# Will this change to a Trainium2 kernel pass its check?

The kernel runs 3 model parts in a row (swinl, fnetl, tinyllama) on the 8 cores of one Trainium2 chip. It is written with Tile and Bass and kept as a source tree under src/, which a build step joins into one file. The check builds it, runs it in the instruction-level simulator with the race detector on, and compares the outputs with a reference. The source before the change passes.

## The change

~~~diff
--- a/src/schedule.py
+++ b/src/schedule.py
@@ -20,7 +20,7 @@
     done = {}
     with tc.tile_critical(name="stack", done=done):
         body(k)
-        arrived = {"y0ng": ("y0ng", "y0ng_own"), "xg": ("xg0", "xg1"), "y1g": ("y1c_0", "y1c_1", "y1r", "y1r_own"), "y2g": [f"y2g_{n}" for n in range(4)]}
+        arrived = {"y0ng": ("y0ng", "y0ng_own"), "xg": ("xg0", "xg1"), "y1g": ("y1c_0", "y1c_1", "y1r", "y1r_own"), **{f"y2g{n}": (f"y2g_{n}",) for n in range(4)}}
         k.close(done, {t: [k.at[m] for m in marks] for t, marks in arrived.items()})
     stores(k, outs)
 def stores(k, outs):
@@ -29,17 +29,18 @@
         (y0[640:, :].rearrange("(g p) c -> p g c", p=128), t["xg"][:]),
         (y0[:640, :].rearrange("(g p) c -> p g c", p=128), t["y0ng"][:]),
         (y1.rearrange("(a p) c -> p a c", p=128), t["y1g"][:]),
-        (y2[:, :], t["y2g"][32:, :]),
+        *((y2[:, 512 * n : 512 * n + 512], t[f"y2g{n}"][32:, :]) for n in range(4)),
     ):
         k.nc.sync.dma_start(out=out, in_=rows, cond=k.rank == 0)
 def body(k):
     nc, t = k.nc, k.t
     for loads in (swinl_loads.stream(k), fnetl_loads.stream(k), tiny_loads.stream_gate_up(k), tiny_loads.stream_down(k)):
         k.stream.add(loads)
+    nc.scalar.preload_act_table(ACT.Exp)
     swinl_loads.small(k)
     k.stream.until("w_v")
     k.rank = nc.sync.partition_id()
-    nc.scalar.preload_act_table(ACT.Exp)
+    swinl_loads.small_late(k)
     consts.first(k)
     k.pe.wait(k.at["ident"])
     warm(k, 46, 7, t["ident"], 128)
@@ -63,10 +64,10 @@
     k.stream.until("sin_d0", k.at["mix2"])
     oproj.begin(k)
     mix.transpose(k, 0, 7)
+    mix.transpose(k, 1, 4)
     oproj.add(k, 0)
-    mix.transpose(k, 1, 4)
+    mix.transpose(k, 2, 5)
     oproj.add(k, 1)
-    mix.transpose(k, 2, 7)
     oproj.add(k, 2)
     ln_in.more_columns(k)
     tables.spread(k, (2, 3, 5, 6))
@@ -76,11 +77,10 @@
     ln_mid.normalize(k)
     ln_mid.transposed(k)
     ln_mid.send(k, "c")
-    k.stream.until("sin_d1", k.at["h2c"])
     consts.pairs(k)
     fnetl_loads.bias_row(k, k.at["x1_1"])
     ln_mid.send(k, "d", k.at["h2cg"])
-    k.stream.until("w_up2_0", k.at["h2cg"])
+    k.stream.until("sin_d1", k.at["h2cg"])
     tables.transpose(k)
     warm(k, 14, 7, hot)
     mlp.up(k, "c", (4, 5, 6))
@@ -97,35 +97,38 @@
     fourier.positions(k, 0, 5, k.dve)
     fourier.positions(k, 1, 6, k.act)
     ln_mid.send(k, "e", k.at["xg1"])
-    for i in range(2):
+    for i in range(3):
         mlp.send(k, "d", i)
     fourier.channels(k)
     first_norm.run(k)
-    mlp.up(k, "e", (6, 7, 0))
+    warm(k, 4, 7, hot)
+    mlp.up(k, "e", (6, 7))
     first_norm.send(k, 2, 1)
     k.stream.until("w_gate2", k.at["x1b"])
+    warm(k, 6, 7, hot)
     rows.transpose(k, 2, "x1g2", (2, 3))
     first_norm.send(k, 0, 2, k.at["x1g2_1"])
     mlp2.up(k, 2, 3, (0, 1, 6, 5))
     mlp2.down(k, 2, 2, 4, (k.dve, k.act))
     k.stream.until("w_up33", k.at["part2_2"])
-    mlp.down(k, "e", (6, 0, 2), (k.act, k.act))
+    mlp.down(k, "e", (6, 2), (k.act, k.act))
     for a in range(2):
         rows.transpose(k, a, "x1g0", (2, 3))
-    for i in range(3):
+    for i in range(2):
         mlp.send(k, "e", i, k.at["red2_2"])
     mlp2.add_parts(k, (2,), (0, 1))
+    warm(k, 6, 7, hot)
     k.at["y1c_own"] = mlp2.second_norm(k, t["y1c"][:], 1)
     rows.send(k, "y1c", t["y1g"], t["y1c"], 2, 1, k.at["y1c_own"])
     mlp2.up(k, 0, 2, (6, 7))
     for a in range(2):
         mlp2.down(k, a, 0, (6, 2)[a], (k.act, k.act))
         mlp2.send(k, a, k.at["y1c_1"])
-    k.stream.until("w_dn3_3", k.at["y1c_1"], k.at["xT1_1"], *(k.at[f"red{b}_sent"] for b in ("c0", "c1", "c2", "d0", "d1")))
+    k.stream.until("w_dn3_3", k.at["y1c_1"], k.at["xT1_1"], *(k.at[f"red{b}_sent"] for b in ("c0", "c1", "c2", "e0", "e1")))
     inputs.gain(k)
     inputs.transposed(k)
     inputs.scale(k)
-    gate_up.matmuls(k, 0, {3: lambda: mlp.finish(k, "d", 6, ((0, 32),), k.at["y0_read"]), 6: lambda: rest_rows(k)})
+    gate_up.matmuls(k, 0, {3: lambda: mlp.finish(k, "d", 6, ((32, 64), (64, 80)), k.at["y0_read"]), 7: lambda: rest_rows(k)})
     gate_up.silu(k, 0)
     gate_up.matmuls(k, 1, {2: lambda: mlp2.add_parts(k, (0, 1), (6, 7)), 6: lambda: rest_norm(k), 9: lambda: gate_up.transpose(k, 0)})
     gate_up.silu(k, 1)
@@ -134,7 +137,7 @@
     down.second_half(k)
     down.finish(k)
 def rest_rows(k):
-    mlp.finish(k, "e", 6, ((32, 64), (64, 80)), k.at["y0_read"])
+    mlp.finish(k, "e", 6, ((0, 32),), k.at["y0_read"])
     mlp.send_rest(k, k.at["y0d1"], k.at["y0e1"])
 def rest_norm(k):
     done = mlp2.second_norm(k, k.t["y1r"][:], 7)
--- a/src/swinl/attention.py
+++ b/src/swinl/attention.py
@@ -68,7 +68,9 @@
     k.at[f"av{p}"] = k.pe.mark(inst)
 def run(k):
     qkv.qk(k, 0, 4, 5)
+    qkv.qk_out(k, 0, 4, 5)
     qkv.qk(k, 1, 6, 7)
+    qkv.qk_out(k, 1, 6, 7)
     scores(k, 0)
     scores(k, 1)
     qkv.v_matmuls(k, 0, 4)
@@ -82,14 +84,15 @@
     transpose(k, 0, 0)
     scores(k, 2)
     transpose(k, 0, 1)
-    qkv.qk(k, 2, 7, 7)
     row_max(k, 2)
     copy_out(k, 0, k.dve)
     transpose(k, 1, 0)
     scores(k, 3)
     transpose(k, 1, 1)
+    qkv.qk(k, 2, 7, 7)
+    exp(k, 2)
+    qkv.qk_out(k, 2, 7, 7)
     values(k, 0)
-    exp(k, 2)
     row_max(k, 3)
     copy_out(k, 1, k.dve)
     exp(k, 3)
--- a/src/swinl/config.py
+++ b/src/swinl/config.py
@@ -2,7 +2,7 @@
 SCALE = 0.176776695
 EPS = 1e-5
 HIDDEN_TILES = 3
-BATCHES = {"c": (5, 8), "d": (0, 2), "e": (2, 5)}
+BATCHES = {"c": (5, 8), "d": (2, 5), "e": (0, 2)}
 VW = 33
 COLS = {"g_a": 0, "b_a": 6, "g_m": 12, "b_m": 18, "b_up": 24}
 ROWS = {"b_q": 48, "b_k": 51}
--- a/src/swinl/ln_in.py
+++ b/src/swinl/ln_in.py
@@ -31,19 +31,20 @@
     k.at["xn1"] = k.dve.mark(nc.vector.tensor_scalar(out=xn[:, 1, :], in0=x[:, 1, :], scalar1=t["mv1"][:, 1, 0:1], scalar2=t["mv1"][:, 1, 1:2], op0=OP.subtract, op1=OP.mult))
 def transposed(k):
     nc, t = k.nc, k.t
-    banks = [k.arena.bank(b, dtype=BF16).rearrange("p (k c) -> p k c", c=256)[:, :3, :] for b in (0, 1)]
+    banks = [k.arena.bank(b, dtype=BF16).rearrange("p (k c) -> p k c", c=256) for b in (0, 1)]
     full = []
     for i in range(2):
         k.pe.wait(k.at[f"xn{i}"])
         for kt in range(6):
-            m = nc.tensor.transpose(banks[kt // 3][:, kt % 3, 128 * i : 128 * i + 128], t["xn"][:, i, :].rearrange("p (c k) -> p k c", k=6)[:, kt, :], t["ident"][:])
-            if i and kt % 3 == 2:
+            m = nc.tensor.transpose(banks[kt // 4][:, kt % 4, 128 * i : 128 * i + 128], t["xn"][:, i, :].rearrange("p (c k) -> p k c", k=6)[:, kt, :], t["ident"][:])
+            if i and kt in (3, 5):
                 full.append(k.pe.mark(m))
     k.dve.wait(full[0], k.at["cols_in"])
     k.act.wait(full[1], k.at["cols_in"])
-    for j in range(3):
-        k.at[f"hT{j}"] = k.dve.mark(nc.vector.tensor_scalar(out=t["hT"][:, j, :], in0=banks[0][:, j, :], scalar1=col(k, "g_a", j), scalar2=col(k, "b_a", j), op0=OP.mult, op1=OP.add))
-        k.at[f"hT{3 + j}"] = k.act.mark(nc.scalar.activation(t["hT"][:, 3 + j, :], banks[1][:, j, :], ACT.Identity, bias=col(k, "b_a", 3 + j), scale=col(k, "g_a", 3 + j)))
-    k.give([k.at["hT2"]], 0)
+    for kt in range(4):
+        k.at[f"hT{kt}"] = k.dve.mark(nc.vector.tensor_scalar(out=t["hT"][:, kt, :], in0=banks[0][:, kt, :], scalar1=col(k, "g_a", kt), scalar2=col(k, "b_a", kt), op0=OP.mult, op1=OP.add))
+    for kt in (4, 5):
+        k.at[f"hT{kt}"] = k.act.mark(nc.scalar.activation(t["hT"][:, kt, :], banks[1][:, kt - 4, :], ACT.Identity, bias=col(k, "b_a", kt), scale=col(k, "g_a", kt)))
+    k.give([k.at["hT3"]], 0)
     k.give([k.at["hT5"]], 1)
 
--- a/src/swinl/loads.py
+++ b/src/swinl/loads.py
@@ -20,6 +20,9 @@
     pb = ins["swinl_pos_bias"][:, :]
     table = lambda i: bass.AP(pb.tensor, pb.offset + 2047 * i + 768, [[1, 32], [4 * 2047, 3], [1, 480]])
     k.at["vtab"] = k.act_side.load([(t["vtab"][32 * i : 32 * i + 32, :, :], table(i)) for i in range(4)])
+    k.late_cols = [cols[n] for n in ("g_m", "b_m", "b_up")]
+def small_late(k):
+    t, ins = k.t, k.ins
     flat = [(t["b_o"][:], ins["swinl_b_o"][:].unsqueeze(0)), (t["b_dn1"][:], ins["swinl_b_down"][:].unsqueeze(0))]
-    k.at["colb"] = k.act_side.load([cols["g_m"], cols["b_m"], cols["b_up"]] + flat)
+    k.at["colb"] = k.sp_side.load(k.late_cols + flat)
 
--- a/src/swinl/plan.py
+++ b/src/swinl/plan.py
@@ -35,20 +35,20 @@
     ("xn2", "x2", 3072, [128, 768], BF16),
     ("y0", "x2", 4608, [128, 768], BF16),
     ("h2c", "x2", 6144, [128, 6, 48], BF16),
-    ("h2d", "x2", 6720, [128, 6, 32], BF16),
-    ("h2e", "x2", 7104, [128, 6, 48], BF16),
+    ("h2d", "x2", 6720, [128, 6, 48], BF16),
+    ("h2e", "x2", 7296, [128, 6, 32], BF16),
     ("h2cg", "w_l3", 45056, [128, 8, 6, 48], BF16),
     ("hidc", "w_l3", 49664, [128, 3, 3, 128], BF16),
     ("partc", "w_l3", 51968, [128, 3, 768], BF16),
     ("redc", "w_l3", 56576, [128, 3, 768], BF16),
-    ("h2dg", "w_l3", 61184, [128, 8, 6, 32], BF16),
-    ("hidd", "w_l3", 64256, [128, 3, 2, 128], BF16),
-    ("partd", "w_l3", 65792, [128, 2, 768], BF16),
-    ("h2eg", "w_in", 0, [128, 8, 6, 48], BF16),
-    ("hide", "w_in", 4608, [128, 3, 3, 128], BF16),
-    ("parte", "w_in", 6912, [128, 3, 768], BF16),
-    ("rede", "w_in", 11520, [128, 3, 768], BF16),
-    ("redd", "w_in", 16128, [128, 2, 768], BF16),
+    ("h2eg", "w_l3", 61184, [128, 8, 6, 32], BF16),
+    ("hide", "w_l3", 64256, [128, 3, 2, 128], BF16),
+    ("parte", "w_l3", 65792, [128, 2, 768], BF16),
+    ("h2dg", "w_in", 0, [128, 8, 6, 48], BF16),
+    ("hidd", "w_in", 4608, [128, 3, 3, 128], BF16),
+    ("partd", "w_in", 6912, [128, 3, 768], BF16),
+    ("redd", "w_in", 11520, [128, 3, 768], BF16),
+    ("rede", "w_in", 16128, [128, 2, 768], BF16),
     ("xg", "x2", 7680, [128, 3, 768], BF16),
     ("y0ng", "x1", 0, [128, 5, 768], BF16),
 ]
--- a/src/swinl/qkv.py
+++ b/src/swinl/qkv.py
@@ -2,7 +2,7 @@
 from src.common.types import ACT, OP
 from src.swinl.config import SCALE
 from src.swinl.ln_in import col
-ORDER = (0, 3, 1, 4, 2, 5)
+ORDER = (0, 4, 1, 2, 5, 3)
 def project(k, w, m, out, loaded):
     nc, t = k.nc, k.t
     k.pe.wait(loaded)
@@ -11,17 +11,18 @@
         inst = nc.tensor.matmul(out, lhsT=t[w][:, kt, 128 * m : 128 * m + 128], rhs=t["hT"][:, kt, :], start=i == 0, stop=i == 5)
     return k.pe.mark(inst)
 def qk(k, m, bank_q, bank_k):
+    k.take(bank_q, bank_k)
+    k.at[f"q_mm{m}"] = project(k, "w_q", m, k.arena.bank(bank_q)[:, :256], k.at["w_q"])
+    k.at[f"k_mm{m}"] = project(k, "w_k", m, k.arena.bank(bank_k)[:, 256:], k.at["w_k"])
+def qk_out(k, m, bank_q, bank_k):
     nc, t = k.nc, k.t
     one = bank_k == bank_q
-    k.take(bank_q, bank_k)
     pq, pk = k.arena.bank(bank_q)[:, :256], k.arena.bank(bank_k)[:, 256:]
-    mq = project(k, "w_q", m, pq, k.at["w_q"])
-    mk = project(k, "w_k", m, pk, k.at["w_k"])
-    k.act.wait(mk, k.at["cols_in"])
+    k.act.wait(k.at[f"k_mm{m}"], k.at["cols_in"])
     if one:
         dq = k.act.mark(nc.scalar.activation(t["qT"][:, m, :], pq, ACT.Identity, bias=col(k, "b_qs", m), scale=SCALE))
     else:
-        k.dve.wait(mq, k.at["cols_in"])
+        k.dve.wait(k.at[f"q_mm{m}"], k.at["cols_in"])
         dq = k.dve.mark(nc.vector.tensor_scalar(out=t["qT"][:, m, :], in0=pq, scalar1=col(k, "b_q", m), scalar2=SCALE, op0=OP.add, op1=OP.mult))
     dk = k.act.mark(nc.scalar.activation(t["kT"][:, m, :], pk, ACT.Identity, bias=col(k, "b_k", m)))
     k.give([dq], bank_q)
--- a/src/tinyllama/down.py
+++ b/src/tinyllama/down.py
@@ -38,5 +38,5 @@
         lane = (k.dve, k.act)[n % 2]
         lane.wait(m)
         done = lane.mark(nc.scalar.copy(t["y2"][rows, :], y[rows, :]) if n % 2 else nc.vector.tensor_copy(t["y2"][rows, :], y[rows, :]))
-        k.exchange.send(f"y2g_{n}", t["y2g"][:, 512 * n : 512 * n + 512], t["y2"][32 * n : 32 * n + 16, :], done, repeat="R b f -> S (R b) f")
+        k.exchange.send(f"y2g_{n}", t[f"y2g{n}"][:], t["y2"][32 * n : 32 * n + 16, :], done, repeat="R b f -> S (R b) f")
 
--- a/src/tinyllama/plan.py
+++ b/src/tinyllama/plan.py
@@ -15,6 +15,6 @@
     ("red3", "w_in", 0, [128, 2048], BF16),
     ("y2", "w_in", 21248, [128, 512], BF16),
     ("square", "w_in", 22272, [128, 1024], BF16),
-    ("y2g", "x1", 19968, [128, 2048], BF16),
+    *((f"y2g{n}", "x1", 19968 + 1024 * n, [128, 512], BF16) for n in range(4)),
 ]
 
~~~

## Review

The diff reorders src/schedule.py, swaps the sizes of batches d and e, and splits y2g into four tiles. From the hunks of src/schedule.py: in which order does body issue its stages, and which waits stand on the calls around the moved lines?

~~~text
$ cat -n src/schedule.py | sed -n '1,80p'
1	from src.common import consts
2	from src.common.kernel import Kernel
3	from src.common.types import ACT
4	from src.common.warm import warm
5	from src.fnetl import first_norm, fourier
6	from src.fnetl import loads as fnetl_loads
7	from src.fnetl import mlp as mlp2
8	from src.fnetl import plan as plan2
9	from src.fnetl import rows, tables
10	from src.tinyllama import down, gate_up, inputs
11	from src.tinyllama import loads as tiny_loads
12	from src.tinyllama import plan as plan3
13	from src.swinl import attention, ln_in, ln_mid
14	from src.swinl import loads as swinl_loads
15	from src.swinl import mix, mlp, oproj, plan
16	def run(tc, ins, outs):
17	    k = Kernel(tc, ins)
18	    for p in (consts.PLAN, plan.PLAN, plan2.PLAN, plan3.PLAN):
19	        k.put(p)
20	    done = {}
21	    with tc.tile_critical(name="stack", done=done):
22	        body(k)
23	        arrived = {"y0ng": ("y0ng", "y0ng_own"), "xg": ("xg0", "xg1"), "y1g": ("y1c_0", "y1c_1", "y1r", "y1r_own"), "y2g": [f"y2g_{n}" for n in range(4)]}
24	        k.close(done, {t: [k.at[m] for m in marks] for t, marks in arrived.items()})
25	    stores(k, outs)
26	def stores(k, outs):
27	    t, (y0, y1, y2) = k.t, outs
28	    for out, rows in (
29	        (y0[640:, :].rearrange("(g p) c -> p g c", p=128), t["xg"][:]),
30	        (y0[:640, :].rearrange("(g p) c -> p g c", p=128), t["y0ng"][:]),
31	        (y1.rearrange("(a p) c -> p a c", p=128), t["y1g"][:]),
32	        (y2[:, :], t["y2g"][32:, :]),
33	    ):
34	        k.nc.sync.dma_start(out=out, in_=rows, cond=k.rank == 0)
35	def body(k):
36	    nc, t = k.nc, k.t
37	    for loads in (swinl_loads.stream(k), fnetl_loads.stream(k), tiny_loads.stream_gate_up(k), tiny_loads.stream_down(k)):
38	        k.stream.add(loads)
39	    swinl_loads.small(k)
40	    k.stream.until("w_v")
41	    k.rank = nc.sync.partition_id()
42	    nc.scalar.preload_act_table(ACT.Exp)
43	    consts.first(k)
44	    k.pe.wait(k.at["ident"])
45	    warm(k, 46, 7, t["ident"], 128)
46	    ln_in.normalize(k)
47	    ln_in.columns(k)
48	    warm(k, 8, 7, t["ident"], 128)
49	    consts.reversal(k)
50	    k.at["v_ones"] = k.pool.mark(nc.gpsimd.memset(t["v"][:, :, :, 32:33], 1.0))
51	    nc.gpsimd.remote_dma_hostgen_rebase()
52	    ln_in.transposed(k)
53	    k.stream.until("w_o", k.at["hT5"])
54	    fnetl_loads.small(k)
55	    tiny_loads.small(k)
56	    k.stream.until("cos_d0")
57	    consts.windows(k)
58	    k.exchange.send("x_got", t["x_got"][:], t["xw"][:], k.at["x0"], k.at["x1"], k.at["w_v"], rearrange="R (S b) h f -> S (R b) h f")
59	    fnetl_loads.tables(k)
60	    k.at["y0_zero"] = k.pool.mark(nc.gpsimd.memset(t["y0"][:], 0.0))
61	    attention.run(k)
62	    nc.scalar.preload_act_table(ACT.Gelu_apprx_tanh)
63	    k.stream.until("sin_d0", k.at["mix2"])
64	    oproj.begin(k)
65	    mix.transpose(k, 0, 7)
66	    oproj.add(k, 0)
67	    mix.transpose(k, 1, 4)
68	    oproj.add(k, 1)
69	    mix.transpose(k, 2, 7)
70	    oproj.add(k, 2)
71	    ln_in.more_columns(k)
72	    tables.spread(k, (2, 3, 5, 6))
73	    k.pe.wait(k.at["w_up1"])
74	    hot = t["w_up1"][:].rearrange("p k c -> p (k c)")[:, :512]
75	    warm(k, 4, 7, hot)
76	    ln_mid.normalize(k)
77	    ln_mid.transposed(k)
78	    ln_mid.send(k, "c")
79	    k.stream.until("sin_d1", k.at["h2c"])
80	    consts.pairs(k)
~~~

The lines showed body up to consts.pairs: stream.until("sin_d1") stands behind h2c and mix.transpose alternates banks 7, 4 and 7 with oproj.add. The next lines of src/schedule.py hold the moved batch calls. In which order do mlp.up, mlp.down, mlp.send and mlp.finish for c, d and e stand there?

~~~text
$ cat -n src/schedule.py | sed -n '80,142p'
80	    consts.pairs(k)
81	    fnetl_loads.bias_row(k, k.at["x1_1"])
82	    ln_mid.send(k, "d", k.at["h2cg"])
83	    k.stream.until("w_up2_0", k.at["h2cg"])
84	    tables.transpose(k)
85	    warm(k, 14, 7, hot)
86	    mlp.up(k, "c", (4, 5, 6))
87	    mlp.down(k, "c", (0, 2, 4), (k.dve, k.act))
88	    for i in range(3):
89	        mlp.send(k, "c", i)
90	    mlp.up(k, "d", (6, 7))
91	    k.dve.wait(k.at["y0_zero"])
92	    mlp.finish(k, "c", 0, ((64, 128),))
93	    k.stream.until("w_up30", k.at["y0c1"])
94	    fourier.residual(k)
95	    mlp.down(k, "d", (6, 2), (k.act, k.act))
96	    warm(k, 6, 5, hot)
97	    fourier.positions(k, 0, 5, k.dve)
98	    fourier.positions(k, 1, 6, k.act)
99	    ln_mid.send(k, "e", k.at["xg1"])
100	    for i in range(2):
101	        mlp.send(k, "d", i)
102	    fourier.channels(k)
103	    first_norm.run(k)
104	    mlp.up(k, "e", (6, 7, 0))
105	    first_norm.send(k, 2, 1)
106	    k.stream.until("w_gate2", k.at["x1b"])
107	    rows.transpose(k, 2, "x1g2", (2, 3))
108	    first_norm.send(k, 0, 2, k.at["x1g2_1"])
109	    mlp2.up(k, 2, 3, (0, 1, 6, 5))
110	    mlp2.down(k, 2, 2, 4, (k.dve, k.act))
111	    k.stream.until("w_up33", k.at["part2_2"])
112	    mlp.down(k, "e", (6, 0, 2), (k.act, k.act))
113	    for a in range(2):
114	        rows.transpose(k, a, "x1g0", (2, 3))
115	    for i in range(3):
116	        mlp.send(k, "e", i, k.at["red2_2"])
117	    mlp2.add_parts(k, (2,), (0, 1))
118	    k.at["y1c_own"] = mlp2.second_norm(k, t["y1c"][:], 1)
119	    rows.send(k, "y1c", t["y1g"], t["y1c"], 2, 1, k.at["y1c_own"])
120	    mlp2.up(k, 0, 2, (6, 7))
121	    for a in range(2):
122	        mlp2.down(k, a, 0, (6, 2)[a], (k.act, k.act))
123	        mlp2.send(k, a, k.at["y1c_1"])
124	    k.stream.until("w_dn3_3", k.at["y1c_1"], k.at["xT1_1"], *(k.at[f"red{b}_sent"] for b in ("c0", "c1", "c2", "d0", "d1")))
125	    inputs.gain(k)
126	    inputs.transposed(k)
127	    inputs.scale(k)
128	    gate_up.matmuls(k, 0, {3: lambda: mlp.finish(k, "d", 6, ((0, 32),), k.at["y0_read"]), 6: lambda: rest_rows(k)})
129	    gate_up.silu(k, 0)
130	    gate_up.matmuls(k, 1, {2: lambda: mlp2.add_parts(k, (0, 1), (6, 7)), 6: lambda: rest_norm(k), 9: lambda: gate_up.transpose(k, 0)})
131	    gate_up.silu(k, 1)
132	    down.first_half(k)
133	    gate_up.transpose(k, 1)
134	    down.second_half(k)
135	    down.finish(k)
136	def rest_rows(k):
137	    mlp.finish(k, "e", 6, ((32, 64), (64, 80)), k.at["y0_read"])
138	    mlp.send_rest(k, k.at["y0d1"], k.at["y0e1"])
139	def rest_norm(k):
140	    done = mlp2.second_norm(k, k.t["y1r"][:], 7)
141	    rows.send_rank0(k, "y1r", k.t["y1g"], k.t["y1r"], 2, done)
~~~

The lines showed the order, and lines 90 and 95, outside the hunks, still pass two banks, (6, 7) and (6, 2), to mlp.up and mlp.down for d, which now covers blocks 2 to 4. From the diff's mlp calls: how does src/swinl/mlp.py pick banks per block, which rows does finish write, and which marks order send, finish and send_rest?

~~~text
$ cat -n src/swinl/mlp.py | sed -n '1,80p'
1	from src.common.gather import to_rank0
2	from src.common.lanes import copy
3	from src.common.types import ACT, OP
4	from src.swinl.config import BATCHES, HIDDEN_TILES
5	from src.swinl.ln_in import col
6	def up(k, batch, banks):
7	    nc, t = k.nc, k.t
8	    lo, hi = BATCHES[batch]
9	    blocks = hi - lo
10	    w = t["w_up1"][:].rearrange("p k (c m) -> p k m c", m=HIDDEN_TILES)
11	    k.pe.wait(k.at[f"h2{batch}g"], k.at["w_up1"])
12	    for m in range(HIDDEN_TILES):
13	        b = banks[m % len(banks)]
14	        k.take(b)
15	        out = k.arena.bank(b)[:, : 128 * blocks]
16	        for kt in range(6):
17	            inst = nc.tensor.matmul(out, lhsT=w[:, kt, m, :], rhs=t[f"h2{batch}g"][:, :, kt, :], start=kt == 0, stop=kt == 5)
18	        k.act.wait(k.pe.mark(inst))
19	        dst = t["hid" + batch][:, m].rearrange("p a (r b) -> p r a b", b=16)
20	        src = out.rearrange("p (r a b) -> p r a b", a=blocks, b=16)
21	        k.at[f"hid{batch}{m}"] = k.act.mark(nc.scalar.activation(dst, src, ACT.Gelu_apprx_tanh, bias=col(k, "b_up", m)))
22	        k.give([k.at[f"hid{batch}{m}"]], b)
23	def down(k, batch, banks, lanes):
24	    nc, t = k.nc, k.t
25	    k.pe.wait(k.at["w_dn1"], *(k.at[f"hid{batch}{m}"] for m in range(HIDDEN_TILES)))
26	    lo, hi = BATCHES[batch]
27	    for i in range(hi - lo):
28	        done, b0 = [], banks[i % len(banks)]
29	        k.take(b0, b0 + 1)
30	        for n, lane in enumerate(lanes):
31	            out = k.arena.bank(b0 + n)[:, :384]
32	            for m in range(HIDDEN_TILES):
33	                inst = nc.tensor.matmul(out, lhsT=t["hid" + batch][:, m, i, :], rhs=t["w_dn1"][:, m, 384 * n : 384 * n + 384], start=m == 0, stop=m == 2)
34	            lane.wait(k.pe.mark(inst))
35	            done.append(copy(k, lane, t["part" + batch][:, i, 384 * n : 384 * n + 384], out))
36	            k.give([done[n]], b0 + n)
37	        k.at[f"part{batch}{i}"] = done
38	def send(k, batch, i, *after):
39	    dst, src = (k.t[name + batch][:, i, :] for name in ("red", "part"))
40	    k.exchange.send(f"red{batch}{i}", dst, src, k.at[f"part{batch}{i}"], *after, rearrange="R (S b) f -> S (R b) f")
41	def finish(k, batch, b0, rows, *after):
42	    nc, t = k.nc, k.t
43	    lo, hi = BATCHES[batch]
44	    k.take(b0, b0 + 1)
45	    for n in range(2):
46	        c, out = slice(384 * n, 384 * n + 384), k.arena.bank(b0 + n)[:, :384]
47	        nc.tensor.matmul(out, lhsT=t["ones"][:], rhs=t["b_dn1"][:, c], start=True, stop=False)
48	        for g in range(lo, hi):
49	            k.pe.wait(k.at[f"red{batch}{g - lo}"])
50	            at = 128 - 16 * g
51	            inst = nc.tensor.matmul(out, lhsT=t["wsel"][:, at : at + 128], rhs=t["red" + batch][:, g - lo, c], start=False, stop=g == hi - 1)
52	        k.dve.wait(k.pe.mark(inst), k.at["x1s1"], *after)
53	        for r0, r1 in rows:
54	            done = k.dve.mark(nc.vector.tensor_tensor(out=t["y0"][r0:r1, c], in0=out[r0:r1, :], in1=t["x1"][r0:r1, c], op=OP.add))
55	        k.give([done], b0 + n)
56	        k.at[f"y0{batch}{n}"] = done
57	        if batch == "c":
58	            k.exchange.send(f"xg{n}", t["xg"][:, :, c], t["y0"][80:128, c], done, repeat="R (a b) f -> S (R b) a f", sizes={"a": 3})
59	def send_rest(k, *after):
60	    rows = lambda r: [(k.t["y0ng"][16 * r : 16 * r + 16, g, :], k.t["y0"][16 * g : 16 * g + 16, :]) for g in range(5)]
61	    to_rank0(k, "y0ng", rows, *after)
~~~

mlp.py lines 13, 28 and 48 to 54 show banks taken modulo the list and row slices passed per call, so up reuses its two banks over three hidden tiles, down its two pairs of banks over three d blocks, and rows 32 to 80 match blocks 2 to 4. The diff moves h2dg, hidd and partd into w_in and h2eg, hide and parte into w_l3, while redd and rede stay in w_in at new offsets. From the diff's src/swinl/plan.py: which tiles share w_in, w_l3, x2 and x1, at which offsets?

~~~text
$ cat -n src/swinl/plan.py | sed -n '1,56p'
1	from src.common.types import BF16, F32
2	PLAN = [
3	    ("w_q", "w_in", 0, [128, 6, 384], BF16),
4	    ("w_k", "w_in", 4608, [128, 6, 384], BF16),
5	    ("w_v", "w_in", 9216, [128, 6, 384], BF16),
6	    ("vtab", "w_in", 13824, [128, 3, 480], BF16),
7	    ("w_o", "w_o", 0, [128, 6, 768], BF16),
8	    ("w_up1", "w_mlp1", 0, [128, 6, 384], BF16),
9	    ("w_dn1", "w_mlp1", 4608, [128, 3, 768], BF16),
10	    ("colb", "const", 1152, [128, 48], BF16),
11	    ("rows", "const", 1248, [6, 128], BF16),
12	    ("cols", "const", 1504, [128, 60], F32),
13	    ("b_o", "const", 1760, [1, 768], BF16),
14	    ("b_dn1", "const", 3296, [1, 768], BF16),
15	    ("st1", "const", 4832, [128, 2, 12], F32),
16	    ("mv1", "const", 4928, [128, 2, 4], F32),
17	    ("mx", "const", 4960, [128, 6, 4], F32),
18	    ("rs", "const", 5056, [128, 3, 8], F32),
19	    ("st2", "const", 5152, [128, 12], F32),
20	    ("mv2", "const", 5216, [128, 4], F32),
21	    ("xw", "w_in", 16704, [128, 2, 768], BF16),
22	    ("p", "w_in", 19776, [128, 2, 4, 256], BF16),
23	    ("xn", "x1", 0, [128, 2, 768], BF16),
24	    ("hT", "x1", 3072, [128, 6, 256], BF16),
25	    ("qT", "x1", 6144, [128, 3, 256], BF16),
26	    ("kT", "x1", 7680, [128, 3, 256], BF16),
27	    ("v", "x1", 9216, [128, 2, 12, 33], BF16),
28	    ("pT", "x1", 10816, [128, 2, 8, 128], BF16),
29	    ("mix", "x1", 14912, [128, 3, 2, 128], BF16),
30	    ("mix_got", "x1", 17984, [128, 3, 2, 128], BF16),
31	    ("mixT", "x1", 19520, [128, 2, 3, 4, 32], BF16),
32	    ("x_got", "x1", 21056, [128, 2, 768], BF16),
33	    ("b_v", "x1", 24128, [1, 384], BF16),
34	    ("x1", "x2", 0, [128, 768], F32),
35	    ("xn2", "x2", 3072, [128, 768], BF16),
36	    ("y0", "x2", 4608, [128, 768], BF16),
37	    ("h2c", "x2", 6144, [128, 6, 48], BF16),
38	    ("h2d", "x2", 6720, [128, 6, 32], BF16),
39	    ("h2e", "x2", 7104, [128, 6, 48], BF16),
40	    ("h2cg", "w_l3", 45056, [128, 8, 6, 48], BF16),
41	    ("hidc", "w_l3", 49664, [128, 3, 3, 128], BF16),
42	    ("partc", "w_l3", 51968, [128, 3, 768], BF16),
43	    ("redc", "w_l3", 56576, [128, 3, 768], BF16),
44	    ("h2dg", "w_l3", 61184, [128, 8, 6, 32], BF16),
45	    ("hidd", "w_l3", 64256, [128, 3, 2, 128], BF16),
46	    ("partd", "w_l3", 65792, [128, 2, 768], BF16),
47	    ("h2eg", "w_in", 0, [128, 8, 6, 48], BF16),
48	    ("hide", "w_in", 4608, [128, 3, 3, 128], BF16),
49	    ("parte", "w_in", 6912, [128, 3, 768], BF16),
50	    ("rede", "w_in", 11520, [128, 3, 768], BF16),
51	    ("redd", "w_in", 16128, [128, 2, 768], BF16),
52	    ("xg", "x2", 7680, [128, 3, 768], BF16),
53	    ("y0ng", "x1", 0, [128, 5, 768], BF16),
54	]
~~~

Beside the swinl plan, the same regions may hold tiles of other stages, as the diff's tinyllama plan shows for w_in and x1. Which further entries of src/ name w_in, w_l3, x1 or x2 with an offset, and does any of them overlap the bytes that d, e or the four y2g tiles take now?

~~~text
$ grep -rnE '"(w_in|w_l3|x1|x2)", *[0-9]|"x1", 19968|\("(w_in|w_l3|x1|x2)",' src
src/swinl/plan.py:3:    ("w_q", "w_in", 0, [128, 6, 384], BF16),
src/swinl/plan.py:4:    ("w_k", "w_in", 4608, [128, 6, 384], BF16),
src/swinl/plan.py:5:    ("w_v", "w_in", 9216, [128, 6, 384], BF16),
src/swinl/plan.py:6:    ("vtab", "w_in", 13824, [128, 3, 480], BF16),
src/swinl/plan.py:21:    ("xw", "w_in", 16704, [128, 2, 768], BF16),
src/swinl/plan.py:22:    ("p", "w_in", 19776, [128, 2, 4, 256], BF16),
src/swinl/plan.py:23:    ("xn", "x1", 0, [128, 2, 768], BF16),
src/swinl/plan.py:24:    ("hT", "x1", 3072, [128, 6, 256], BF16),
src/swinl/plan.py:25:    ("qT", "x1", 6144, [128, 3, 256], BF16),
src/swinl/plan.py:26:    ("kT", "x1", 7680, [128, 3, 256], BF16),
src/swinl/plan.py:27:    ("v", "x1", 9216, [128, 2, 12, 33], BF16),
src/swinl/plan.py:28:    ("pT", "x1", 10816, [128, 2, 8, 128], BF16),
src/swinl/plan.py:29:    ("mix", "x1", 14912, [128, 3, 2, 128], BF16),
src/swinl/plan.py:30:    ("mix_got", "x1", 17984, [128, 3, 2, 128], BF16),
src/swinl/plan.py:31:    ("mixT", "x1", 19520, [128, 2, 3, 4, 32], BF16),
src/swinl/plan.py:32:    ("x_got", "x1", 21056, [128, 2, 768], BF16),
src/swinl/plan.py:33:    ("b_v", "x1", 24128, [1, 384], BF16),
src/swinl/plan.py:34:    ("x1", "x2", 0, [128, 768], F32),
src/swinl/plan.py:35:    ("xn2", "x2", 3072, [128, 768], BF16),
src/swinl/plan.py:36:    ("y0", "x2", 4608, [128, 768], BF16),
src/swinl/plan.py:37:    ("h2c", "x2", 6144, [128, 6, 48], BF16),
src/swinl/plan.py:38:    ("h2d", "x2", 6720, [128, 6, 32], BF16),
src/swinl/plan.py:39:    ("h2e", "x2", 7104, [128, 6, 48], BF16),
src/swinl/plan.py:40:    ("h2cg", "w_l3", 45056, [128, 8, 6, 48], BF16),
src/swinl/plan.py:41:    ("hidc", "w_l3", 49664, [128, 3, 3, 128], BF16),
src/swinl/plan.py:42:    ("partc", "w_l3", 51968, [128, 3, 768], BF16),
src/swinl/plan.py:43:    ("redc", "w_l3", 56576, [128, 3, 768], BF16),
src/swinl/plan.py:44:    ("h2dg", "w_l3", 61184, [128, 8, 6, 32], BF16),
src/swinl/plan.py:45:    ("hidd", "w_l3", 64256, [128, 3, 2, 128], BF16),
src/swinl/plan.py:46:    ("partd", "w_l3", 65792, [128, 2, 768], BF16),
src/swinl/plan.py:47:    ("h2eg", "w_in", 0, [128, 8, 6, 48], BF16),
src/swinl/plan.py:48:    ("hide", "w_in", 4608, [128, 3, 3, 128], BF16),
src/swinl/plan.py:49:    ("parte", "w_in", 6912, [128, 3, 768], BF16),
src/swinl/plan.py:50:    ("rede", "w_in", 11520, [128, 3, 768], BF16),
src/swinl/plan.py:51:    ("redd", "w_in", 16128, [128, 2, 768], BF16),
src/swinl/plan.py:52:    ("xg", "x2", 7680, [128, 3, 768], BF16),
src/swinl/plan.py:53:    ("y0ng", "x1", 0, [128, 5, 768], BF16),
src/tinyllama/plan.py:3:    ("w_gate", "w_l3", 0, [128, 16, 704], BF16),
src/tinyllama/plan.py:4:    ("w_up3", "w_l3", 22528, [128, 16, 704], BF16),
src/tinyllama/plan.py:5:    ("w_dn3", "w_l3", 45056, [128, 6, 2048], BF16),
(53 lines in all)
~~~

The lines showed swinl's places: w_q to p fill w_in from 0 to 23,872, and w_dn3 starts at w_l3 45056, over c and the old d; the list was cut at 40 of 53 lines. New warm calls also read hot, cut from w_up1 in w_mlp1. Which other tiles lie in w_mlp1, w_in and w_l3?

~~~text
$ grep -rnE '"(w_mlp1|w_in|w_l3)", [0-9]' src
src/swinl/plan.py:3:    ("w_q", "w_in", 0, [128, 6, 384], BF16),
src/swinl/plan.py:4:    ("w_k", "w_in", 4608, [128, 6, 384], BF16),
src/swinl/plan.py:5:    ("w_v", "w_in", 9216, [128, 6, 384], BF16),
src/swinl/plan.py:6:    ("vtab", "w_in", 13824, [128, 3, 480], BF16),
src/swinl/plan.py:8:    ("w_up1", "w_mlp1", 0, [128, 6, 384], BF16),
src/swinl/plan.py:9:    ("w_dn1", "w_mlp1", 4608, [128, 3, 768], BF16),
src/swinl/plan.py:21:    ("xw", "w_in", 16704, [128, 2, 768], BF16),
src/swinl/plan.py:22:    ("p", "w_in", 19776, [128, 2, 4, 256], BF16),
src/swinl/plan.py:40:    ("h2cg", "w_l3", 45056, [128, 8, 6, 48], BF16),
src/swinl/plan.py:41:    ("hidc", "w_l3", 49664, [128, 3, 3, 128], BF16),
src/swinl/plan.py:42:    ("partc", "w_l3", 51968, [128, 3, 768], BF16),
src/swinl/plan.py:43:    ("redc", "w_l3", 56576, [128, 3, 768], BF16),
src/swinl/plan.py:44:    ("h2dg", "w_l3", 61184, [128, 8, 6, 32], BF16),
src/swinl/plan.py:45:    ("hidd", "w_l3", 64256, [128, 3, 2, 128], BF16),
src/swinl/plan.py:46:    ("partd", "w_l3", 65792, [128, 2, 768], BF16),
src/swinl/plan.py:47:    ("h2eg", "w_in", 0, [128, 8, 6, 48], BF16),
src/swinl/plan.py:48:    ("hide", "w_in", 4608, [128, 3, 3, 128], BF16),
src/swinl/plan.py:49:    ("parte", "w_in", 6912, [128, 3, 768], BF16),
src/swinl/plan.py:50:    ("rede", "w_in", 11520, [128, 3, 768], BF16),
src/swinl/plan.py:51:    ("redd", "w_in", 16128, [128, 2, 768], BF16),
src/tinyllama/plan.py:3:    ("w_gate", "w_l3", 0, [128, 16, 704], BF16),
src/tinyllama/plan.py:4:    ("w_up3", "w_l3", 22528, [128, 16, 704], BF16),
src/tinyllama/plan.py:5:    ("w_dn3", "w_l3", 45056, [128, 6, 2048], BF16),
src/tinyllama/plan.py:15:    ("red3", "w_in", 0, [128, 2048], BF16),
src/tinyllama/plan.py:16:    ("y2", "w_in", 21248, [128, 512], BF16),
src/tinyllama/plan.py:17:    ("square", "w_in", 22272, [128, 1024], BF16),
src/fnetl/plan.py:24:    ("t1", "w_in", 19200, [128, 512], F32),
src/fnetl/plan.py:25:    ("x1g", "w_l3", 45056, [128, 3, 1024], BF16),
~~~

The list shows that w_mlp1 holds only w_up1 and w_dn1, so hot stays intact. By the diff, redd ends at 11520+4608=16128 and rede at 16128+3072=19200, where the listed t1 starts; h2eg, hide and parte then sit under w_dn3. Open: w_dn3's load guard, y2g as four tiles, banks 5, 6, 7. From the diff's k.close and k.take: how does src/common/kernel.py place tiles and pass marks and banks?

~~~text
$ cat -n src/common/kernel.py | sed -n '1,70p'
1	from src.common.arena import Arena
2	from src.common.exchange import Exchange
3	from src.common.lanes import Lane
4	from src.common.stream import Side, Stream
5	class Kernel:
6	    def __init__(self, tc, ins):
7	        self.tc, self.nc, self.ins = tc, tc.nc, ins
8	        nc = tc.nc
9	        self.pe, self.act, self.dve = Lane(tc, nc.tensor, "pe"), Lane(tc, nc.scalar, "act"), Lane(tc, nc.vector, "dve")
10	        self.pool, self.sp = Lane(tc, nc.gpsimd, "pool"), Lane(tc, nc.sync, "sp")
11	        self.arena = Arena(nc)
12	        self.t, self.at, self.sent = {}, {}, []
13	        self.bank_free = {b: () for b in range(8)}
14	        self.stream, self.exchange = Stream(self), Exchange(self)
15	        self.act_side, self.pool_side, self.sp_side = Side(self, self.act, "aside"), Side(self, self.pool, "pside"), Side(self, self.sp, "sside")
16	    def put(self, plan):
17	        for name, zone, offset, shape, dtype in plan:
18	            self.t[name] = self.arena.put(name, zone, offset, shape, dtype)
19	    def take(self, *banks):
20	        for b in banks:
21	            self.pe.wait(*self.bank_free[b])
22	    def give(self, marks, *banks):
23	        for b in banks:
24	            self.bank_free[b] = tuple(marks)
25	    def close(self, done, early):
26	        for sem, n in self.sent:
27	            self.pool.wait((sem, n))
28	        self.pool.mark(self.nc.gpsimd.memset(self.t["tiny"][:, 2:3], 0.0))
29	        early = dict(early)
30	        for name in list(early):
31	            for other in self.arena.aliases(name):
32	                early.setdefault(other, early[name])
33	        rest = [t[:] for n, t in self.t.items() if n not in early]
34	        for lane in (self.pe, self.act, self.dve, self.pool):
35	            done[lane.sem, lane.n] = list(rest)
36	        for name, marks in early.items():
37	            for sem, n in marks:
38	                done.setdefault((sem, n), []).append(self.t[name][:])
~~~

kernel.py 19-24 show take makes PE wait on the last give of a bank, an ordering in program order; 29-38 attach marks per name, so four y2g tiles each keep their own. Open: banks 4, 5 and 7 for mix.transpose before oproj.add, bank 7 across qk, exp and scores. From k.take in the diff: which stages take or give which banks?

~~~text
$ grep -rnE 'k\.(take|give)\(|arena\.bank\([0-9]' src
src/swinl/mix.py:7:    pm = k.arena.bank(6 + m % 2)[:, : 8 * VW].rearrange("p (s h c) -> p s h c", s=2, c=VW)
src/swinl/mix.py:12:    k.give([k.at[f"mix{m}"]], 6 + m % 2)
src/swinl/mix.py:16:    k.take(bank)
src/swinl/mix.py:26:    k.give([k.at[f"mixT{m}"]], bank)
src/swinl/ln_mid.py:13:        k.give([k.at[f"x1s{n}"]], n)
src/swinl/ln_mid.py:27:        k.take(b)
src/swinl/ln_mid.py:40:    k.give([a], 2)
src/swinl/ln_mid.py:41:    k.give([b], 3)
src/swinl/mlp.py:14:        k.take(b)
src/swinl/mlp.py:22:        k.give([k.at[f"hid{batch}{m}"]], b)
src/swinl/mlp.py:29:        k.take(b0, b0 + 1)
src/swinl/mlp.py:36:            k.give([done[n]], b0 + n)
src/swinl/mlp.py:44:    k.take(b0, b0 + 1)
src/swinl/mlp.py:55:        k.give([done], b0 + n)
src/swinl/ln_in.py:8:    pc = k.arena.bank(2, dtype=BF16)[:, :6]
src/swinl/ln_in.py:14:    k.give([k.at["cols_in"]], 2)
src/swinl/ln_in.py:47:    k.give([k.at["hT2"]], 0)
src/swinl/ln_in.py:48:    k.give([k.at["hT5"]], 1)
src/swinl/attention.py:9:    k.take(b0, b0 + 1)
src/swinl/attention.py:27:    s = k.arena.bank(2 * (p % 2), 2).rearrange("p (j c) -> p j c", c=256)
src/swinl/attention.py:39:    k.give([k.at[f"p{p}_1"]], b0, b0 + 1)
src/swinl/attention.py:44:        k.take(bank)
src/swinl/attention.py:55:    k.give([k.at[f"pT{p}"]], bank)
src/swinl/attention.py:60:        k.take(6 + m % 2)
src/swinl/attention.py:62:    out = k.arena.bank(6 + m % 2)[:, : 8 * VW].rearrange("p (s h c) -> p s h c", s=2, c=VW)
src/swinl/qkv.py:16:    k.take(bank_q, bank_k)
src/swinl/qkv.py:27:    k.give([dq], bank_q)
src/swinl/qkv.py:28:    k.give([dk], bank_k)
src/swinl/qkv.py:32:    k.take(bank)
src/swinl/qkv.py:43:    k.give([k.at[f"v{i}"]], bank)
src/swinl/oproj.py:3:    k.take(0, 1)
src/common/warm.py:2:    k.take(bank)
src/tinyllama/down.py:11:    k.take(*BANKS)
src/tinyllama/down.py:24:        k.give([done], BANKS[n])
src/tinyllama/down.py:28:    k.take(SUM)
src/tinyllama/inputs.py:14:        k.take(b)
src/tinyllama/inputs.py:29:        k.give([k.at[f"hT3_{kt}"]], b)
src/tinyllama/gate_up.py:8:    k.take(*BANKS[c])
src/tinyllama/gate_up.py:25:    k.give([k.at[f"hid3_{c}"]], *BANKS[c])
src/tinyllama/gate_up.py:30:    k.take(b)
(63 lines in all)
~~~

The list, cut at 40 of 63 lines, showed oproj on banks 0 and 1 (oproj.py:3), ln_mid.py:40-41 on 2 and 3, and warm taking its bank (warm.py:2), so mix.transpose on 4, 5, 7 meets no open accumulation shown. Next the diff's stream.until and sp_side.load: in src/common/stream.py, which waits, queues and semaphores does a load carry?

~~~text
$ cat -n src/common/stream.py | sed -n '1,60p'
1	RING = 3
2	PIECE = 4096
3	class Stream:
4	    def __init__(self, k):
5	        self.k, self.n, self.queue = k, 0, []
6	        self.ring = [k.tc.alloc_semaphore(f"load_{i}") for i in range(RING)]
7	    def add(self, loads):
8	        for name, dst, src in loads:
9	            rows = dst.shape[1] if len(dst.shape) == 3 else 1
10	            step = rows
11	            while step > 1 and 2 * step * dst.shape[-1] > PIECE:
12	                step = -(-step // 2)
13	            for lo in range(0, rows, step):
14	                hi = min(lo + step, rows)
15	                part = (dst, src) if rows == 1 else (dst[:, lo:hi, :], src[:, lo:hi, :])
16	                self.queue.append((name if hi == rows else None, *part))
17	    def until(self, last, *after):
18	        k = self.k
19	        k.sp.wait(*after)
20	        while True:
21	            name, dst, src = self.queue.pop(0)
22	            i, turn = self.n % RING, self.n // RING
23	            self.n += 1
24	            if turn:
25	                k.sp.wait((self.ring[i], 16 * turn))
26	            k.nc.sync.dma_start(out=dst, in_=src).then_inc(self.ring[i], 16)
27	            self.pieces = getattr(self, "pieces", []) + [(self.ring[i], 16 * (turn + 1))]
28	            if name:
29	                k.at[name], self.pieces = self.pieces, []
30	            if name == last:
31	                return
32	class Side:
33	    def __init__(self, k, lane, name):
34	        self.k, self.lane, self.name, self.n = k, lane, name, 0
35	    def load(self, parts, *after):
36	        sem = self.k.tc.alloc_semaphore(f"{self.name}_{self.n}")
37	        self.n += 1
38	        self.lane.wait(*after)
39	        for dst, src in parts:
40	            self.lane.e.dma_start(out=dst, in_=src).then_inc(sem, 16)
41	        return sem, 16 * len(parts)
~~~

stream.py 36 and 40 show one semaphore allocated per side load, and 17-31 a load in program order behind the until marks; sin_d1 now stands behind h2cg, w_up2_0 behind y0c1. Open: exchange order, since d sends three pieces and e two, and e0_sent guards w_dn3. From k.exchange.send in mlp.py: which semaphores, counts and queue does src/common/exchange.py use?

~~~text
$ cat -n src/common/exchange.py | sed -n '1,75p'
1	class Exchange:
2	    def __init__(self, k):
3	        self.k, self.n = k, 0
4	    def send(self, name, dst, src, *after, **form):
5	        k, tc = self.k, self.k.tc
6	        got, sent = tc.alloc_semaphore(f"got_{self.n}", fresh=True), tc.alloc_semaphore(f"sent_{self.n}")
7	        self.n += 1
8	        k.pool.wait(*after)
9	        i = k.nc.gpsimd.remote_dma_broadcast_einops(dst, src, remote_sem=got, local_sem=sent, **form)
10	        k.at[name] = got, i.ins.remote_sem_inc()
11	        k.at[name + "_sent"] = sent, k.nc.gpsimd.remote_dma_broadcast_local_sem_inc
12	        k.sent.append(k.at[name + "_sent"])
~~~

exchange.py 6, 8 and 10-12 show a got and a sent semaphore allocated per send, got with fresh=True, and Pool waiting in program order, so each send has its own counts. Open: the diff puts qk(2), exp(2) and qk_out(2) ahead of values(0). In src/swinl/attention.py, which buffer does exp write, which waits does it carry, and which banks stand between qk and qk_out?

~~~text
$ cat -n src/swinl/attention.py | sed -n '24,103p'
24	    k.at[f"s{p}"] = k.pe.mark(inst)
25	def row_max(k, p):
26	    nc, t = k.nc, k.t
27	    s = k.arena.bank(2 * (p % 2), 2).rearrange("p (j c) -> p j c", c=256)
28	    k.dve.wait(k.at[f"s{p}"])
29	    k.at[f"mx{p}"] = k.dve.mark(nc.vector.tensor_reduce(out=t["mx"][:, p, :], in_=s, axis=AX.X, op=OP.max, negate=True))
30	def exp(k, p):
31	    nc, t = k.nc, k.t
32	    b0 = 2 * (p % 2)
33	    s = k.arena.bank(b0, 2).rearrange("p (j c) -> p j c", c=256)
34	    k.act.wait(k.at[f"mx{p}"], *([k.at[f"tr{p - 2}_1"]] if p > 1 else []))
35	    for j in range(4):
36	        inst = nc.scalar.activation(t["p"][:, p % 2, j, :], s[:, j, :], ACT.Exp, bias=t["mx"][:, p, j : j + 1])
37	        if j % 2:
38	            k.at[f"p{p}_{j // 2}"] = k.act.mark(inst)
39	    k.give([k.at[f"p{p}_1"]], b0, b0 + 1)
40	def transpose(k, p, j):
41	    nc, t = k.nc, k.t
42	    bank = 4 + p % 2
43	    if j == 0:
44	        k.take(bank)
45	    out = k.arena.bank(bank, dtype=BF16).rearrange("p (j c) -> p j c", c=128)
46	    k.pe.wait(k.at[f"p{p}_{j}"])
47	    for kt in range(2):
48	        for slot in range(2):
49	            inst = nc.tensor.transpose(out[:, 4 * j + 2 * kt + slot, :], t["p"][:, p % 2, 2 * j + slot, 128 * kt : 128 * kt + 128], t["ident"][:])
50	    k.at[f"tr{p}_{j}"] = k.pe.mark(inst)
51	def copy_out(k, p, lane):
52	    bank = 4 + p % 2
53	    lane.wait(k.at[f"tr{p}_1"], *([k.at[f"av{p - 2}"]] if p > 1 else []))
54	    k.at[f"pT{p}"] = copy(k, lane, k.t["pT"][:, p % 2], k.arena.bank(bank, dtype=BF16).rearrange("p (j c) -> p j c", c=128))
55	    k.give([k.at[f"pT{p}"]], bank)
56	def values(k, p):
57	    nc, t = k.nc, k.t
58	    m = p // 2
59	    if p % 2 == 0:
60	        k.take(6 + m % 2)
61	    k.pe.wait(k.at["v0"], k.at["v1"], k.at["v_ones"], k.at[f"pT{p}"])
62	    out = k.arena.bank(6 + m % 2)[:, : 8 * VW].rearrange("p (s h c) -> p s h c", s=2, c=VW)
63	    for j in range(2):
64	        h = 2 * p + j
65	        for slot in range(2):
66	            for kt in range(2):
67	                inst = nc.tensor.matmul(out[:, slot, h % 4, :], lhsT=t["pT"][:, p % 2, 4 * j + 2 * kt + slot, :], rhs=t["v"][:, kt, h, :], start=kt == 0, stop=kt == 1)
68	    k.at[f"av{p}"] = k.pe.mark(inst)
69	def run(k):
70	    qkv.qk(k, 0, 4, 5)
71	    qkv.qk(k, 1, 6, 7)
72	    scores(k, 0)
73	    scores(k, 1)
74	    qkv.v_matmuls(k, 0, 4)
75	    qkv.v_matmuls(k, 1, 5)
76	    row_max(k, 0)
77	    row_max(k, 1)
78	    exp(k, 0)
79	    qkv.v_out(k, 0, 4)
80	    qkv.v_out(k, 1, 5)
81	    exp(k, 1)
82	    transpose(k, 0, 0)
83	    scores(k, 2)
84	    transpose(k, 0, 1)
85	    qkv.qk(k, 2, 7, 7)
86	    row_max(k, 2)
87	    copy_out(k, 0, k.dve)
88	    transpose(k, 1, 0)
89	    scores(k, 3)
90	    transpose(k, 1, 1)
91	    values(k, 0)
92	    exp(k, 2)
93	    row_max(k, 3)
94	    copy_out(k, 1, k.dve)
95	    exp(k, 3)
96	    transpose(k, 2, 0)
97	    scores(k, 4)
98	    transpose(k, 2, 1)
99	    values(k, 1)
100	    row_max(k, 4)
101	    mix.divide(k, 0)
102	    transpose(k, 3, 0)
103	    scores(k, 5)
~~~

attention.py 34 and 44-60 close that order: exp(2) waits mx2 and tr0_1, both issued earlier, slots alternate by p % 2, and no take of bank 7 stands between qk(2) and qk_out(2). Open: columns and waits for h2d and h2e, whose widths swap. From ln_mid.send in the diff: does src/swinl/ln_mid.py slice and mark per batch from BATCHES?

~~~text
$ cat -n src/swinl/ln_mid.py | sed -n '1,65p'
1	from src.common import norm
2	from src.common.types import ACT, BF16, OP
3	from src.swinl.config import BATCHES, EPS
4	from src.swinl.ln_in import col
5	def normalize(k):
6	    nc, t = k.nc, k.t
7	    for n in range(2):
8	        y = k.arena.bank(n)[:, :384]
9	        k.dve.wait(k.at[f"x1_{n}"])
10	        m = k.dve.mark(nc.vector.bn_stats(out=t["st2"][:, 6 * n : 6 * n + 6], in_=y))
11	        k.act.wait(m)
12	        k.at[f"x1s{n}"] = k.act.mark(nc.scalar.copy(t["x1"][:, 384 * n : 384 * n + 384], y))
13	        k.give([k.at[f"x1s{n}"]], n)
14	    ready = norm.finish(k, t["st2"][:], t["mv2"][:], EPS, m)
15	    m = norm.shift(k, t["mv2"][:], ready)
16	    k.act.wait(m, k.at["x1s1"])
17	    k.at["xn2_1"] = k.act.mark(nc.scalar.activation(t["xn2"][:, 384:], t["x1"][:, 384:], ACT.Identity, bias=t["mv2"][:, 2:3], scale=t["mv2"][:, 1:2]))
18	    k.dve.wait(k.at["x1s0"])
19	    k.at["xn2_0"] = k.dve.mark(nc.vector.tensor_scalar(out=t["xn2"][:, :384], in0=t["x1"][:, :384], scalar1=t["mv2"][:, 0:1], scalar2=t["mv2"][:, 1:2], op0=OP.subtract, op1=OP.mult))
20	def transposed(k):
21	    nc, t = k.nc, k.t
22	    banks = []
23	    xn = t["xn2"][:].rearrange("p (c k) -> p k c", k=6)
24	    k.pe.wait(k.at["xn2_0"], k.at["xn2_1"])
25	    for half in range(2):
26	        b = 2 + half
27	        k.take(b)
28	        pt = k.arena.bank(b, dtype=BF16).rearrange("p (k c) -> p k c", c=128)
29	        for j in range(3):
30	            kt = 3 * half + j
31	            inst = nc.tensor.transpose(pt[:, j, :], xn[:, kt, :], t["ident"][:])
32	        (k.dve, k.act)[half].wait(k.pe.mark(inst), k.at["cols"])
33	        banks.append(pt)
34	    for batch, (lo, hi) in BATCHES.items():
35	        for j in range(3):
36	            src, dst = [b[:, j, 16 * lo : 16 * hi] for b in banks], t["h2" + batch]
37	            a = k.dve.mark(nc.vector.tensor_scalar(out=dst[:, j, :], in0=src[0], scalar1=col(k, "g_m", j), scalar2=col(k, "b_m", j), op0=OP.mult, op1=OP.add))
38	            b = k.act.mark(nc.scalar.activation(dst[:, 3 + j, :], src[1], ACT.Identity, bias=col(k, "b_m", 3 + j), scale=col(k, "g_m", 3 + j)))
39	        k.at["h2" + batch] = [a, b]
40	    k.give([a], 2)
41	    k.give([b], 3)
42	def send(k, batch, *after):
43	    src, dst = k.t["h2" + batch][:].rearrange("p k c -> p (k c)"), k.t[f"h2{batch}g"][:].rearrange("p r k c -> p r (k c)")
44	    k.exchange.send(f"h2{batch}g", dst, src, k.at["h2" + batch], *after, repeat="R p c -> S p R c")
~~~

ln_mid.py 34-39 take columns and marks from BATCHES, and 42-44 send the whole tile of the batch named in the call, so h2d and h2e, whose shapes the diff swaps too, follow the swapped widths. Not read: gate_up.matmuls beyond its hooks, the body of aliases, who waits on colb, the fnetl places of sin_d1 and w_up2_0, and src/tinyllama/loads. Does the changed kernel pass the build, the race detector and the comparison?

## Verdict

1. The change swaps the block ranges of d and e with their memory, delays colb, sin_d1 and w_up2_0, splits y2g, and reorders attention and mix, and adds three warm calls.
2. Places: redd ends at 11520+4608=16128, rede at 16128+3072=19200, where t1 starts (fnetl/plan.py:24). The y2g parts cover the old bytes; kernel.py:29-38 gives each its marks.
3. w_in: h2dg is sent after h2cg, which carries all cores' h2c. h2c follows attention, so the w_q, w_k and w_v reads are likely over.
4. w_l3: w_dn3 covers h2eg, hide and parte now. The until guard names e0 and e1 sent; part e follows hide and h2eg (mlp.py:11-37). This risk weighs most and comes out ordered.
5. red3 overlaps h2dg; each sender likely passes finish d, waiting on redd (mlp.py:49), before it sends red3.
6. Batches: ln_mid.py:34-44 and mlp.py:8-54 follow BATCHES; banks are reused modulo the list through take and give. Finish rows 32-80 and 0-32 match the blocks.
7. Semaphores: allocated per send (exchange.py:6) and per side load (stream.py:36).
8. Attention: exp(2) needs mx2 and tr0_1, both earlier; bank 7 stays taken until qk_out. hot stays intact, since w_mlp1 holds only w_up1 and w_dn1, which do not overlap.
9. Open, weighed as small: the places of sin_d1 and w_up2_0, whose loads move later, gate_up's hook steps, and the wait on colb.

Forecast: passes.

## The check

~~~text
tile_stack_swinl_fnetl_tinyllama.py: 38 modules, 1337 lines
Relative error of output 0 in the simulator: 4.185e-03
Relative error of output 1 in the simulator: 5.132e-03
Relative error of output 2 in the simulator: 6.487e-03
1 passed
~~~

## What the pass rests on

The check printed 1 passed, so the forecast held. Safety now rests on e0_sent and e1_sent in the until before w_dn3_3. From stream_down in src/schedule.py: into which row of w_dn3 does the streamed load w_dn3_3 write, and does it reach parte at w_l3 65792?

~~~text
$ grep -rnE 'w_dn3|w_up3|def stream' src/tinyllama
src/tinyllama/down.py:8:        inst = nc.tensor.matmul(k.arena.bank(BANKS[n]), lhsT=t["hidT3"][:w, m, :], rhs=t["w_dn3"][:w, m, 512 * n : 512 * n + 512], start=m == 0, stop=m == HID_TILES - 1)
src/tinyllama/down.py:12:    k.pe.wait(k.at["hidT3_0"], k.at["w_dn3_0"], k.at["w_dn3_1"])
src/tinyllama/down.py:17:    k.pe.wait(k.at["hidT3_1"], *(k.at[f"w_dn3_{i}"] for i in range(4)))
src/tinyllama/plan.py:4:    ("w_up3", "w_l3", 22528, [128, 16, 704], BF16),
src/tinyllama/plan.py:5:    ("w_dn3", "w_l3", 45056, [128, 6, 2048], BF16),
src/tinyllama/loads.py:2:def stream_down(k):
src/tinyllama/loads.py:5:        out.append((f"w_dn3_{i}", t["w_dn3"][:, lo:hi, :], tiled(src[128 * lo : 128 * hi, :])))
src/tinyllama/loads.py:6:    return out + [("w_dn3_3", t["w_dn3"][:64, 5, :], src[640:, :])]
src/tinyllama/loads.py:7:def stream_gate_up(k):
src/tinyllama/loads.py:10:        for name, src in (("w_gate", "tinyllama_w_gate"), ("w_up3", "tinyllama_w_up")):
src/tinyllama/gate_up.py:10:        k.pe.wait(k.at[f"hT3_{kt}"], k.at[f"w_gate{kt // 4}"], k.at[f"w_up3{kt // 4}"])
src/tinyllama/gate_up.py:11:        for b, w in zip(BANKS[c], ("w_gate", "w_up3")):
~~~

From the red sent marks in the diff and exchange.py line 11: where in src/ do marks ending in _sent stand, and does a wait on e0_sent or e1_sent exist at another place than the until before w_dn3_3?

~~~text
$ grep -rnE '_sent|y1c_1|xT1_1|xT\{' src
src/swinl/mix.py:25:        k.at[f"mixT{m}"] = copy(k, lane, dst, pt[:, i, :].rearrange("p (w h b) -> p w h b", h=2, b=16))
src/swinl/mix.py:26:    k.give([k.at[f"mixT{m}"]], bank)
src/swinl/oproj.py:12:    k.pe.wait(k.at["w_o"], k.at[f"mixT{m}"])
src/schedule.py:23:        arrived = {"y0ng": ("y0ng", "y0ng_own"), "xg": ("xg0", "xg1"), "y1g": ("y1c_0", "y1c_1", "y1r", "y1r_own"), **{f"y2g{n}": (f"y2g_{n}",) for n in range(4)}}
src/schedule.py:126:        mlp2.send(k, a, k.at["y1c_1"])
src/schedule.py:127:    k.stream.until("w_dn3_3", k.at["y1c_1"], k.at["xT1_1"], *(k.at[f"red{b}_sent"] for b in ("c0", "c1", "c2", "e0", "e1")))
src/common/exchange.py:11:        k.at[name + "_sent"] = sent, k.nc.gpsimd.remote_dma_broadcast_local_sem_inc
src/common/exchange.py:12:        k.sent.append(k.at[name + "_sent"])
src/common/gather.py:8:    got, sent = k.tc.alloc_semaphore(f"{name}_got", fresh=True), k.tc.alloc_semaphore(f"{name}_sent")
src/tinyllama/inputs.py:11:    k.pe.wait(k.at["y1c_0"], k.at["y1c_1"])
src/tinyllama/inputs.py:33:    k.act.wait(k.at["y1c_0"], k.at["y1c_1"])
src/fnetl/mlp.py:8:    k.pe.wait(k.at["w_up2_0"], k.at["w_up2_1"], *(k.at[f"xT{a}_{h}"] for a in range(lo, hi) for h in range(2)))
src/fnetl/rows.py:28:        k.at[f"xT{a}_{h}"] = copy(k, lane, t["xT"][:, 4 * h : 4 * h + 4, a, :], pt)
src/fnetl/rows.py:29:        k.give([k.at[f"xT{a}_{h}"]], banks[h])
~~~

tinyllama/loads.py:6 shows w_dn3_3 writing row 5 on 64 partitions, from 45056+5*4096=65536 to 69632, over parte at 65792 to 68864; in the lines printed, the sent marks of e are waited for at schedule.py:127 besides the closing loop of kernel.py:26. Does the kernel fail when e0 and e1 leave that wait, and with which message?

The wait on rede0_sent and rede1_sent at src/schedule.py:127 holds the load of w_dn3 until the broadcasts of red e have read parte, which now lies under w_dn3's row 5. The marks y1c_1 and xT1_1 order the PE reads of h2eg and hide, since rows.transpose for row block 1 follows mlp.down e on PE, but they likely do not show that those broadcasts have finished reading. Without the two marks the load should overwrite parte with nothing ordering it, and the race detector should report it.

~~~diff
--- a/src/schedule.py
+++ b/src/schedule.py
@@ -124,7 +124,7 @@
     for a in range(2):
         mlp2.down(k, a, 0, (6, 2)[a], (k.act, k.act))
         mlp2.send(k, a, k.at["y1c_1"])
-    k.stream.until("w_dn3_3", k.at["y1c_1"], k.at["xT1_1"], *(k.at[f"red{b}_sent"] for b in ("c0", "c1", "c2", "e0", "e1")))
+    k.stream.until("w_dn3_3", k.at["y1c_1"], k.at["xT1_1"], *(k.at[f"red{b}_sent"] for b in ("c0", "c1", "c2")))
     inputs.gain(k)
     inputs.transposed(k)
     inputs.scale(k)
~~~

The build should pass and the run should end with RaceCondition: the w_dn3_3 load into w_l3 likely writes bytes of parte that the red e broadcast still reads without an order between them.

~~~text
tile_stack_swinl_fnetl_tinyllama.py: 38 modules, 1337 lines
E   concourse.bass_interp.WorkerRaceCondition: Worker process crashed during simulation: 1 (exit code 1), 2 (exit code 1), 3 (exit code 1), 4 (exit code 1), 5 (exit code 1), 6 (exit code 1), 7 (exit code 1), 8 (exit code 1)
E   Worker 1 raised bass_rust.RaceCondition: Single-core race (core 0)
E   WRITE(timed_kernel/w_dn3_185) without proper synchronization with prior op READ(timed_kernel/parte_147) that updates sent_20 to 16, but this WRITE only waited on sent_20 >= 0. The prior op reads the source of core 0's remote-DMA group 20: 1 of 8 directions arrived; core 0 semaphore 156: arrival value 16, this WRITE is ordered after 0 (semaphore values counted in increments since the start of the program). The current op is SDMA packets on HWDGE queue of SP (qSPDynamicHW) engines 0,1,2,3,4,5,6,7,8,9,10,11,12,13,14,15 (#60 on engine 0).
E   Prior Instruction I-1464 :  PL RemoteDMABroadcastHostgenTriggerAnt wait:S[got_19]>=16 out=[dt.bfloat16@timed_kernel/rede_152_set:[[1536, 128], [1, 768]]] in=[dt.bfloat16@timed_kernel/parte_147_set:[[1536, 128], [1, 768]]] contiguous_bytes=1536 remote_sem=156 remote_sem_name=got_20 local_sem_update=SyncUpdate(sync_type='semaphore', id=157, ant_name='sent_20', update_mode='sem-add-imm', update_value=16, update_reg=None) src_stride_d=4194304 src_stride_i=262144 src_stride_j=0 dst_stride_s=4194304 dst_stride_i=262144 dst_stride_j=0 dim_i=16 dim_j=1 dst_shared=False cce=0 cce_dtype=0 replica_group_size=8 port_peer_only=False  layer=timed_kernel
E   Current Instruction I-1597 :  SP DMACopy wait:S[load_0]>=256 out=[dt.bfloat16@timed_kernel/w_dn3_185_set+10240:[[12288, 64], [1, 2048]]] in=[dt.bfloat16@tinyllama_w_down_set+1310720:[[2048, 64], [1, 2048]]] queue=qSPDynamicHW mode=Copy oob_is_err=True cce_op=AluOpType.bypass single_packet=False ant_dge_precooked=False  update:S[load_0]+=16 layer=timed_kernel
E   Prior READ AP: PhysicalAccessPattern(ap=[[1536, 16], [1, 768]], offset=0, dtype=dt.bfloat16, dynamic_ap_info=None, memref='timed_kernel/parte_147', memsetref='timed_kernel/parte_147_set', shape_register=None, bass_ap=None)
E   Current WRITE AP: PhysicalAccessPattern(ap=[[12288, 64], [1, 2048]], offset=10240, dtype=dt.bfloat16, dynamic_ap_info=None, memref='timed_kernel/w_dn3_185', memsetref='timed_kernel/w_dn3_185_set', shape_register=None, bass_ap=None)
E   Shadow view of prior READ:1217
E   Shadow view of current WRITE:1366
E   Prior Instruction Traceback:
E     File "test_sim_stack_swinl_fnetl_tinyllama.py", line 1161, in test_tile_stack_swinl_fnetl_tinyllama
E       _rtest()
E     File "test_sim_stack_swinl_fnetl_tinyllama.py", line 867, in test_tile_stack_swinl_fnetl_tinyllama
E       _ret = tile_stack_swinl_fnetl_tinyllama_kernel(tc, ins, outs)
E     File "src/main.py:6, in tile_stack_swinl_fnetl_tinyllama_kernel
E       schedule__run(tc, ins, outs)
E     File "src/schedule.py:22, in schedule__run
E       schedule__body(k)
E     File "src/schedule.py:118, in schedule__body
E       swinl_mlp__send(k, "e", i, k.at["red2_2"])
E     File "src/swinl/mlp.py:40, in swinl_mlp__send
E       k.exchange.send(f"red{batch}{i}", dst, src, k.at[f"part{batch}{i}"], *after, rearrange="R (S b) f -> S (R b) f")
E     File "src/common/exchange.py:9, in send
E       i = k.nc.gpsimd.remote_dma_broadcast_einops(dst, src, remote_sem=got, local_sem=sent, **form)
E     File "concourse/bass.py", line 830, in remote_dma_broadcast_einops
E   Current Instruction Traceback:
E     File "test_sim_stack_swinl_fnetl_tinyllama.py", line 1161, in test_tile_stack_swinl_fnetl_tinyllama
E       _rtest()
E     File "test_sim_stack_swinl_fnetl_tinyllama.py", line 867, in test_tile_stack_swinl_fnetl_tinyllama
E       _ret = tile_stack_swinl_fnetl_tinyllama_kernel(tc, ins, outs)
E     File "src/main.py:6, in tile_stack_swinl_fnetl_tinyllama_kernel
E       schedule__run(tc, ins, outs)
E     File "src/schedule.py:22, in schedule__run
E       schedule__body(k)
E     File "src/schedule.py:127, in schedule__body
E       k.stream.until("w_dn3_3", k.at["y1c_1"], k.at["xT1_1"], *(k.at[f"red{b}_sent"] for b in ("c0", "c1", "c2")))
E     File "src/common/stream.py:26, in until
E       k.nc.sync.dma_start(out=dst, in_=src).then_inc(self.ring[i], 16)
E   caused by RuntimeError: in instruction I-1597: OpDebugInfo(OpDebugInfoData { op_name: None, tensorizer_id: None, filename: Some("tile_stack_swinl_fnetl_tinyllama.py"), lineno: Some(107), bass_funcname: Some("common_stream__Stream.until"), kernel_name: Some("test_tile_stack_swinl_fnetl_tinyllama:timed_kernel"), 
E   (The other workers' errors are in this exception's `raised`, and on stderr.)
1 failed
~~~

## Why

The change puts parte at w_l3 65792, under row 5 of w_dn3; that row starts at 45056 + 5*4096 = 65536. In src/schedule.py the until that ends with w_dn3_3 now waits for rede0_sent and rede1_sent, so the load follows the broadcasts' reads of parte. With both marks removed, worker 1 raised RaceCondition: the SP write of w_dn3 was ordered after 0 on sent_20, which the read of parte updates to 16. That report names the first block of parte, so it does not isolate rede1_sent. The passing run does not isolate the attention reorder, the later loads or the split of y2g. In these sources, the load of w_dn3 held where its until named the sent marks of the batch whose part tile lay under row 5, and failed where they were removed.

Read before the verdict: src/schedule.py:1-80, src/schedule.py:80-142, src/swinl/mlp.py:1-80, src/swinl/plan.py:1-56, src/common/kernel.py:1-70, src/common/stream.py:1-60, src/common/exchange.py:1-75, src/swinl/attention.py:24-103, src/swinl/ln_mid.py:1-65.
